# Will this change to a Trainium2 kernel pass its check?

The kernel runs 3 model parts in a row (beit, dsv2, gptneo) on the 8 cores of one Trainium2 chip. It is written with Tile and Bass and kept as a source tree under src/, which a build step joins into one file. The check builds it, runs it in the instruction-level simulator with the race detector on, and compares the outputs with a reference. The source before the change passes.

## The change

~~~diff
--- a/src/common/banks.py
+++ b/src/common/banks.py
@@ -2,6 +2,7 @@
 BANK = 2048
 WIDE = (0, 1, 2, 7)
 TURN = (3, 4)
+HIGH = (3, 4, 5, 6)
 SMALL = (5, 6)
 class Banks:
     def __init__(self, pool):
--- a/src/common/pipes.py
+++ b/src/common/pipes.py
@@ -14,23 +14,30 @@
     return last
 def whole(tile):
     return tile[:] if tile.shape[0] == 128 else tile.tensor.ap()
-def rows(env, name, part, pairs, reads, rows=128):
+def rows(env, name, part, pairs, reads, rows=128, ring=WIDE):
     nc, (pe, act, dve) = env.nc, env.pipes.take()
     chunks = [slice(c, c + 512) for c in range(0, part.shape[1], 512)]
-    banks = [env.ps.take(WIDE, (512,), rows=rows) for _ in chunks]
-    listed, read = [*map(whole, (part, *banks))], [*map(whole, reads)]
+    banks = [env.ps.take(ring, (512,), rows=rows) for _ in chunks]
+    sides = ((nc.vector, nc.vector.tensor_copy, dve), (nc.scalar, nc.scalar.copy, act))
     n = len(chunks)
-    with env.tc.tile_critical(name=name, done={(dve, (n + 1) // 2): listed, (act, n // 2): listed, (pe, n): listed + read}):
+    done = {(sides[i % 2][2], i // 2 + 1): [whole(bank)] for i, bank in enumerate(banks)}
+    done[pe, n] = [*map(whole, reads)]
+    for i in (n - 1, n - 2):
+        done[sides[i % 2][2], i // 2 + 1].append(whole(part))
+    with env.tc.tile_critical(name=name, done=done):
         for i, (cols, bank) in enumerate(zip(chunks, banks)):
             products(nc, bank[:], pairs(cols)).then_inc(pe, 1)
-            engine, copy, done = ((nc.vector, nc.vector.tensor_copy, dve), (nc.scalar, nc.scalar.copy, act))[i % 2]
+            engine, copy, count = sides[i % 2]
             engine.wait_ge(pe, i + 1)
-            copy(part[:, cols], bank[:]).then_inc(done, 1)
-def gated(env, name, hid, sizes, gates, ups, act_func, weights, scratch, reads):
+            copy(part[:, cols], bank[:]).then_inc(count, 1)
+def gated(env, name, hid, sizes, gates, ups, act_func, weights, scratch, reads, weigh):
     nc, (pe, act, dve), count = env.nc, env.pipes.take(), len(sizes)
     banks = [[env.ps.take(WIDE, (128,)) for _ in range(2)] for _ in range(len(WIDE) // 2)]
-    listed = [*map(whole, (hid, *(t for pair in (*banks, *scratch) for t in pair), *reads))]
-    done = {(pe, 2 * count): listed, (act, count): listed, (dve, 2 * count): listed}
+    done = {(pe, 2 * count): [*map(whole, reads)], (act, count): []}
+    for used in (banks, scratch):
+        for m in range(count - len(used), count):
+            done.setdefault((dve, 2 * (m + 1)), []).extend(map(whole, used[m % len(used)]))
+    done[dve, 2 * count].extend(map(whole, (hid, *weigh)))
     with env.tc.tile_critical(name=name, done=done) as section:
         env.mark(name, section)
         for m, n in enumerate(sizes):
--- a/src/dsv2/experts.py
+++ b/src/dsv2/experts.py
@@ -1,4 +1,5 @@
 from src.common import pipes
+from src.common.banks import HIGH
 from src.common.types import ACT, SHARE
 from src.dsv2.config import EXPERT, HID, KT, MT, TT
 SIZES = [min(128, HID - m * 128) for m in range(MT)]
@@ -10,12 +11,12 @@
             return None
         return sb["dsv2.gate" if m * 128 + SIZES[m] <= EXPERT else "dsv2.gate_mixed"][:, here]
     scratch = [(sb[f"dsv2.silu{i}"], sb[f"dsv2.lifted{i}"]) for i in range(3)]
-    hid, reads = sb[f"dsv2.hid{a % 2}"], [acts, *(sb[f"dsv2.{n}"] for n in ("w_gate", "w_up", "gate", "gate_mixed"))]
-    pipes.gated(env, f"dsv2_up{a}", hid, SIZES, block(sb["dsv2.w_gate"]), block(sb["dsv2.w_up"]), ACT.Silu, weight, scratch, reads)
+    hid, reads, weigh = sb[f"dsv2.hid{a}"], (acts, sb["dsv2.w_gate"], sb["dsv2.w_up"]), (sb["dsv2.gate"], sb["dsv2.gate_mixed"])
+    pipes.gated(env, f"dsv2_up{a}", hid, SIZES, block(sb["dsv2.w_gate"]), block(sb["dsv2.w_up"]), ACT.Silu, weight, scratch, reads, weigh)
     yield
 def down(env, a):
-    sb, part, hid, w = env.sb, env.sb[f"dsv2.part{a % 2}"], env.sb[f"dsv2.hid{a % 2}"], env.sb["dsv2.w_down"]
-    pipes.rows(env, f"dsv2_down{a}", part, lambda cols: [(hid[:n, m, :], w[:n, m, cols]) for m, n in enumerate(SIZES)], (hid, w))
+    sb, part, hid, w = env.sb, env.sb[f"dsv2.part{a % 2}"], env.sb[f"dsv2.hid{a}"], env.sb["dsv2.w_down"]
+    pipes.rows(env, f"dsv2_down{a}", part, lambda cols: [(hid[:n, m, :], w[:n, m, cols]) for m, n in enumerate(SIZES)], (hid, w), ring=HIGH)
     yield
     if a == TT - 1:
         env.ex.gather(sb["neo.x_parts"][:], part[128 - SHARE :, :], "R t n -> S (R t) n")
--- a/src/dsv2/finish.py
+++ b/src/dsv2/finish.py
@@ -6,7 +6,7 @@
     nc, sb, y = env.nc, env.sb, env.sb["dsv2.yT"][:, a]
     ps = reduce.columns(env, sb["dsv2.parts"][:, a], KT)
     nc.vector.tensor_tensor(y, ps[:], sb["dsv2.x2T"][:, a], ALU.add)
-    rows = sb["dsv2.y_rows"]
+    rows = sb[f"dsv2.y_rows{a}"]
     yield
     for c in range(0, KT, 8):
         turned = env.ps.take(TURN, (1024,), BF, SHARE)
--- a/src/dsv2/plan.py
+++ b/src/dsv2/plan.py
@@ -37,10 +37,10 @@
     Buf("dsv2.w_gate", (KT, HID), BF, "beit.attention", "neo.cache"),
     Buf("dsv2.w_up", (KT, HID), BF, "beit.attention", "neo.cache"),
     *(Buf(f"dsv2.{n}{i}", (128,), BF, "dsv2.experts", "neo.attention") for n in ("silu", "lifted") for i in range(3)),
-    *(Buf(f"dsv2.hid{i}", (MT, 128), BF, "dsv2.experts", "neo.attention") for i in range(2)),
+    *(Buf(f"dsv2.hid{a}", (MT, 128), BF, "dsv2.experts", "neo.cache") for a in range(TT)),
     Buf("dsv2.w_down", (MT, D), BF, "dsv2.attention", "neo.attention"),
     Buf("dsv2.yT", (TT, KT, SHARE), BF, "dsv2.experts", "end"),
-    Buf("dsv2.y_rows", (D,), BF, "dsv2.experts", "end", SHARE),
+    *(Buf(f"dsv2.y_rows{a}", (D,), BF, "neo.attention", "end", SHARE) for a in range(TT)),
     Buf("dsv2.hT", (8, KH, OWN), BF, "beit.qkv", "dsv2.experts"),
     Buf("dsv2.latT", (8, BLOCKS, OWN), BF, "beit.qkv", "dsv2.attention"),
     Buf("dsv2.parts", (TT, D), BF, "dsv2.attention", "end"),
--- a/src/gptneo/plan.py
+++ b/src/gptneo/plan.py
@@ -4,7 +4,7 @@
 from src.common.types import BF, F32
 from src.gptneo.config import B, D, DH, HEADS, KT, PAIRS, PAST, VECTORS
 BUFS = [
-    *vectors.bufs("neo", VECTORS, "neo.cache", "neo.cache"),
+    *vectors.bufs("neo", VECTORS, "neo.attention", "neo.cache"),
     Buf("neo.k_past", (B, HEADS, DH), BF, "dsv2.norm", "dsv2.experts"),
     Buf("neo.kT", (HEADS, B, PAST), BF, "dsv2.experts", "neo.attention"),
     *(Buf(f"neo.w_{n}", (KT, HEADS * DH), BF, "neo.cache", "neo.attention") for n in "qkv"),
@@ -25,8 +25,8 @@
     Buf("neo.part", (D,), BF, "neo.attention", "end", B),
     Buf("neo.base", (D,), F32, "neo.attention", "end", B),
     Buf("neo.y", (D,), BF, "neo.attention", "end", B),
-    Buf("neo.res", (8, KT, B), BF, "dsv2.attention", "neo.cache"),
-    Buf("neo.x_parts", (D,), BF, "dsv2.attention", "neo.cache"),
+    Buf("neo.res", (8, KT, B), BF, "dsv2.attention", "neo.attention"),
+    Buf("neo.x_parts", (D,), BF, "dsv2.attention", "neo.attention"),
     Buf("neo.parts", (D,), BF, "dsv2.attention", "end"),
 ]
 LANDING = ("neo.res", "neo.x_parts", "neo.parts")
--- a/src/schedule.py
+++ b/src/schedule.py
@@ -82,19 +82,18 @@
         beit_finish.send_first(env)
         env.tc.no_sync_barrier()
         env.phase("dsv2.experts")
-        run_all(neo_cache.run(env))
         U = lambda a: dsv2_experts.up(env, a)
         D, F = (lambda a: dsv2_experts.down(env, a)), (lambda a: dsv2_finish.run(env, a))
-        run_all(U(0))
         rows = lambda t: beit_finish.output(env, t)
-        run_all(D(0))
-        weave(chain(rows(1), rows(3)), chain(rows(2), rows(0)))
+        run_all(U(0), D(0))
+        weave(neo_cache.run(env), chain(rows(1), rows(3)), chain(rows(2), rows(0)))
         env.phase("neo.cache", env.marks["beit.rows"])
         run_all(U(1), U(2), D(2))
         norms.load_tables(env, env.marks["dsv2_up2"])
-        run_all(D(1), F(0))
+        run_all(D(1))
+        env.phase("neo.attention")
+        run_all(F(0))
         weave(neo_norm.run(env), F(2))
-        env.phase("neo.attention")
         run_all(neo_qkv.run(env), F(1), neo_attention.run(env), neo_project.run(env), neo_finish.base(env), neo_finish.run(env))
 def run(env):
     with env.tc.manual_schedule(engines={ENG.PE, ENG.Pool}):
~~~

## Review

The change rewrites the release counts in src/common/pipes.py and moves buffers and phases. What does the present source of src/common/pipes.py show about the sections, their done lists and the engines that wait?

~~~text
$ cat -n src/common/pipes.py | sed -n '1,70p'
1	from src.common.banks import WIDE
2	from src.common.types import ALU
3	SETS = 3
4	class Pipes:
5	    def __init__(self, tc):
6	        self.sets = [[tc.alloc_semaphore(f"pipe{i}_{n}") for n in ("pe", "act", "dve")] for i in range(SETS)]
7	        self.turn = 0
8	    def take(self):
9	        self.turn += 1
10	        return self.sets[self.turn % SETS]
11	def products(nc, out, pairs):
12	    for i, (lhsT, rhs) in enumerate(pairs):
13	        last = nc.tensor.matmul(out, lhsT=lhsT, rhs=rhs, start=i == 0, stop=i == len(pairs) - 1)
14	    return last
15	def whole(tile):
16	    return tile[:] if tile.shape[0] == 128 else tile.tensor.ap()
17	def rows(env, name, part, pairs, reads, rows=128):
18	    nc, (pe, act, dve) = env.nc, env.pipes.take()
19	    chunks = [slice(c, c + 512) for c in range(0, part.shape[1], 512)]
20	    banks = [env.ps.take(WIDE, (512,), rows=rows) for _ in chunks]
21	    listed, read = [*map(whole, (part, *banks))], [*map(whole, reads)]
22	    n = len(chunks)
23	    with env.tc.tile_critical(name=name, done={(dve, (n + 1) // 2): listed, (act, n // 2): listed, (pe, n): listed + read}):
24	        for i, (cols, bank) in enumerate(zip(chunks, banks)):
25	            products(nc, bank[:], pairs(cols)).then_inc(pe, 1)
26	            engine, copy, done = ((nc.vector, nc.vector.tensor_copy, dve), (nc.scalar, nc.scalar.copy, act))[i % 2]
27	            engine.wait_ge(pe, i + 1)
28	            copy(part[:, cols], bank[:]).then_inc(done, 1)
29	def gated(env, name, hid, sizes, gates, ups, act_func, weights, scratch, reads):
30	    nc, (pe, act, dve), count = env.nc, env.pipes.take(), len(sizes)
31	    banks = [[env.ps.take(WIDE, (128,)) for _ in range(2)] for _ in range(len(WIDE) // 2)]
32	    listed = [*map(whole, (hid, *(t for pair in (*banks, *scratch) for t in pair), *reads))]
33	    done = {(pe, 2 * count): listed, (act, count): listed, (dve, 2 * count): listed}
34	    with env.tc.tile_critical(name=name, done=done) as section:
35	        env.mark(name, section)
36	        for m, n in enumerate(sizes):
37	            (gate, up), (silu, lifted) = banks[m % len(banks)], scratch[m % len(scratch)]
38	            if m >= len(banks):
39	                nc.tensor.wait_ge(dve, 2 * (m - len(banks) + 1))
40	            products(nc, gate[:n], gates(m)).then_inc(pe, 1)
41	            products(nc, up[:n], ups(m)).then_inc(pe, 1)
42	            nc.scalar.wait_ge(pe, 2 * m + 1)
43	            if m >= len(scratch):
44	                nc.scalar.wait_ge(dve, 2 * (m - len(scratch) + 1))
45	            nc.scalar.activation(silu[:n], gate[:n], act_func).then_inc(act, 1)
46	            nc.vector.wait_ge(pe, 2 * m + 2)
47	            weight = weights(m)
48	            if weight is None:
49	                nc.vector.tensor_copy(lifted[:n], up[:n]).then_inc(dve, 1)
50	            else:
51	                nc.vector.tensor_tensor(lifted[:n], up[:n], weight[:n], ALU.mult).then_inc(dve, 1)
52	            nc.vector.wait_ge(act, m + 1)
53	            nc.vector.wait_ge(dve, 2 * m + 1)
54	            nc.vector.tensor_tensor(hid[:n, m, :], lifted[:n], silu[:n], ALU.mult).then_inc(dve, 1)
~~~

Lines 17 to 54 show that gated listed all its tiles under all three counters, and that rows listed part and the banks under all three but its reads under pe alone. The change lists tiles under fewer counters, which could lose waits. The hazards are early release of banks in rows and gated, and bank sharing of the new HIGH ring. How does src/common/banks.py place banks?

~~~text
$ cat -n src/common/banks.py | sed -n '1,60p'
1	from src.common.types import F32, P
2	BANK = 2048
3	WIDE = (0, 1, 2, 7)
4	TURN = (3, 4)
5	SMALL = (5, 6)
6	class Banks:
7	    def __init__(self, pool):
8	        self.pool, self.count, self.turn = pool, 0, {}
9	    def take(self, ring, shape, dtype=F32, rows=P):
10	        i = self.turn.get(ring, 0)
11	        self.turn[ring] = (i + 1) % len(ring)
12	        self.count += 1
13	        label = f"bank{ring[i]}_{self.count}"
14	        return self.pool.tile([rows, *shape], dtype, name=label, tag=label, offset=ring[i] * BANK)
~~~

In src/common/banks.py each take makes a new tile with its own tag at offset ring[i] * 2048, so HIGH at 3 to 6 lies on TURN and SMALL banks. For the sequence of the sections and of the phases, what does the present src/schedule.py import, and what does it do before the dsv2.experts phase?

~~~text
$ cat -n src/schedule.py | sed -n '1,80p'
1	from src.beit import attention as beit_attention
2	from src.beit import ffn as beit_ffn
3	from src.beit import finish as beit_finish
4	from src.beit import norm as beit_norm
5	from src.beit import plan as beit_plan
6	from src.beit import project as beit_project
7	from src.beit import qkv as beit_qkv
8	from src.beit.config import ORDER
9	from src.common import norms, warm
10	from src.common.order import chain, pipeline, weave
11	from src.common.order import run as run_all
12	from src.common.types import BF, ENG
13	from src.dsv2 import attention as dsv2_attention
14	from src.dsv2 import experts as dsv2_experts
15	from src.dsv2 import finish as dsv2_finish
16	from src.dsv2 import fold as dsv2_fold
17	from src.dsv2 import hand as dsv2_hand
18	from src.dsv2 import lift as dsv2_lift
19	from src.dsv2 import plan as dsv2_plan
20	from src.dsv2 import project as dsv2_project
21	from src.dsv2 import query as dsv2_query
22	from src.gptneo import attention as neo_attention
23	from src.gptneo import cache as neo_cache
24	from src.gptneo import finish as neo_finish
25	from src.gptneo import norm as neo_norm
26	from src.gptneo import plan as neo_plan
27	from src.gptneo import project as neo_project
28	from src.gptneo import qkv as neo_qkv
29	PHASES = [
30	    "start", "beit.qkv", "beit.attention", "beit.ffn", "dsv2.hand", "dsv2.attention", "dsv2.norm",
31	    "dsv2.experts", "neo.cache", "neo.attention", "end",
32	]
33	def first_half(env):
34	    env.phase("start")
35	    norms.load_tables(env)
36	    warm.spin(env, 34)
37	    env.load_own([*beit_plan.own_loads(env), *dsv2_plan.own_loads(env)])
38	    env.phase("beit.qkv")
39	    with env.ex.open("beit", [env.sb[n] for n in (*beit_plan.LANDING, *dsv2_plan.HANDED)], 12):
40	        weave(beit_norm.run(env), beit_qkv.run(env))
41	        env.phase("beit.attention")
42	        attention = [beit_attention.run(env, t) for t in ORDER]
43	        next(attention[0])
44	        beit_qkv.values(env)
45	        pipeline(attention)
46	        beit_norm.own(env)
47	        beit_project.fold_bias(env)
48	        warm.spin(env, 20)
49	        project = beit_project.run(env, 0)
50	        next(project)
51	        env.stream.issue("w1", env.marks["beit.project0"])
52	        run_all(project, beit_project.run(env, 1))
53	        env.tc.no_sync_barrier()
54	        env.phase("beit.ffn")
55	        env.vec.turn("dsv2")
56	        dsv2_fold.tables(env)
57	        dsv2_fold.run(env)
58	        U = lambda t: beit_ffn.run(env, t)
59	        F = lambda t: beit_finish.run(env, t)
60	        warm.spin(env, 16)
61	        pipeline([U(1), U(2), U(3)])
62	        env.phase("dsv2.hand")
63	        env.stream.issue("w2", env.marks["beit.up1"])
64	        weave(F(1), U(0))
65	        norms.load_tables(env, env.marks["beit.up0.last"])
66	        run_all(F(2), F(3), dsv2_hand.run(env), F(0))
67	        warm.spin(env, 8)
68	def second_half(env):
69	    env.phase("dsv2.attention")
70	    env.landing["dsv2_rows"] = env.nc.dram_tensor("dsv2_rows", [3, 8, 16, 2048], BF)
71	    landing = [*(env.sb[n] for n in (*beit_plan.LANDING_LATE, *dsv2_plan.LANDING, *neo_plan.LANDING)), *env.landing.values()]
72	    with env.ex.open("dsv2", landing, 16):
73	        block = lambda a: chain(dsv2_attention.run(env, a), dsv2_project.run(env, a))
74	        N = lambda a: dsv2_project.norm(env, a)
75	        query, lift = dsv2_query.run(env), dsv2_lift.run(env)
76	        next(query), next(lift)
77	        run_all(lift, query)
78	        env.stream.issue("w3", env.marks["dsv2.lift"])
79	        pipeline([block(0), block(1), block(2)])
80	        env.phase("dsv2.norm")
~~~

To find the files that set memory placement, phases and marks: which lines of src define phase and mark or use env.phase and env.marks, define Buf, or call pipes.rows and pipes.gated?

~~~text
$ grep -rnE 'def phase|def mark|class Buf|pipes\.rows|pipes\.gated|env\.phase|env\.marks|class Env|PHASES|alloc_sbuf|tile_pool' src
src/main.py:24:        env.sb = Arena(stack.enter_context(tc.sbuf_pool(name="arena", bufs=1)), bufs, schedule.PHASES)
src/gptneo/project.py:6:    pipes.rows(env, "neo_project", part, lambda cols: [(mix[:, h * B : (h + 1) * B], w[:, h, cols]) for h in range(HEADS)], (mix, w), B)
src/schedule.py:29:PHASES = [
src/schedule.py:34:    env.phase("start")
src/schedule.py:38:    env.phase("beit.qkv")
src/schedule.py:41:        env.phase("beit.attention")
src/schedule.py:51:        env.stream.issue("w1", env.marks["beit.project0"])
src/schedule.py:54:        env.phase("beit.ffn")
src/schedule.py:62:        env.phase("dsv2.hand")
src/schedule.py:63:        env.stream.issue("w2", env.marks["beit.up1"])
src/schedule.py:65:        norms.load_tables(env, env.marks["beit.up0.last"])
src/schedule.py:69:    env.phase("dsv2.attention")
src/schedule.py:78:        env.stream.issue("w3", env.marks["dsv2.lift"])
src/schedule.py:80:        env.phase("dsv2.norm")
src/schedule.py:84:        env.phase("dsv2.experts")
src/schedule.py:92:        env.phase("neo.cache", env.marks["beit.rows"])
src/schedule.py:94:        norms.load_tables(env, env.marks["dsv2_up2"])
src/schedule.py:97:        env.phase("neo.attention")
src/common/arena.py:5:class Buf(NamedTuple):
src/common/env.py:2:class Env:
src/common/env.py:7:    def mark(self, name, inst):
src/common/env.py:10:    def phase(self, name, gate=None):
src/beit/ffn.py:23:    pipes.rows(env, f"beit_down{t}", part, lambda cols: [(hid[:, m, :], sb["beit.w_down"][:, m, cols]) for m in range(MT)], (hid, sb["beit.w_down"]))
src/dsv2/experts.py:14:    pipes.gated(env, f"dsv2_up{a}", hid, SIZES, block(sb["dsv2.w_gate"]), block(sb["dsv2.w_up"]), ACT.Silu, weight, scratch, reads)
src/dsv2/experts.py:18:    pipes.rows(env, f"dsv2_down{a}", part, lambda cols: [(hid[:n, m, :], w[:n, m, cols]) for m, n in enumerate(SIZES)], (hid, w))
src/dsv2/project.py:7:    pipes.rows(env, f"dsv2_project{a}", part, lambda cols: [(mix[:, a, h, :], w[:, h, cols]) for h in range(HEADS)], (mix, w))
~~~

pipes.gated has one caller and rows has four. The result located Buf at line 5 of src/common/arena.py, with src/main.py handing Arena the phase list. How does the arena choose offsets, and may a buffer whose live range starts in a phase overlap one that ends in an earlier phase?

~~~text
$ cat -n src/common/arena.py | sed -n '1,80p'
1	from random import Random
2	from typing import NamedTuple
3	from src.common.types import F32, P
4	ALIGN = 64
5	class Buf(NamedTuple):
6	    name: str
7	    shape: tuple
8	    dtype: object
9	    first: str
10	    last: str
11	    rows: int = P
12	    @property
13	    def bytes(self):
14	        n = 4 if self.dtype == F32 else 2
15	        for s in self.shape:
16	            n *= s
17	        return -(-n // ALIGN) * ALIGN
18	def fit(order, spans):
19	    offsets, done = {}, []
20	    for b in order:
21	        lo, hi = spans[b.name]
22	        taken = sorted((offsets[o.name], offsets[o.name] + o.bytes) for o in done if spans[o.name][0] <= hi and lo <= spans[o.name][1])
23	        spot = 0
24	        for start, end in taken:
25	            if spot + b.bytes <= start:
26	                break
27	            spot = max(spot, end)
28	        offsets[b.name] = spot
29	        done.append(b)
30	    return offsets, max(offsets[b.name] + b.bytes for b in order)
31	def place(bufs, stages, tries=60):
32	    at = {name: i for i, name in enumerate(stages)}
33	    spans = {b.name: (at[b.first], at[b.last]) for b in bufs}
34	    assert len(spans) == len(bufs), "two buffers of one name"
35	    assert all(lo <= hi for lo, hi in spans.values()), "a span that ends before it begins"
36	    life = {b.name: spans[b.name][1] - spans[b.name][0] + 1 for b in bufs}
37	    draw, best = Random(1), None
38	    for n in range(tries):
39	        blur = 0 if n < 2 else 1.5
40	        weight = {b.name: b.bytes * (life[b.name] if n else 1) * 2 ** draw.uniform(-blur, blur) for b in bufs}
41	        found = fit(sorted(bufs, key=lambda b: (-weight[b.name], b.name)), spans)
42	        if best is None or found[1] < best[1]:
43	            best = found
44	    return best
45	class Arena:
46	    def __init__(self, pool, bufs, stages):
47	        self.pool, self.bufs, self.made = pool, {b.name: b for b in bufs}, {}
48	        self.offsets, self.used = place(bufs, stages)
49	        self.at, self.now = {name: i for i, name in enumerate(stages)}, 0
50	    def __getitem__(self, name):
51	        b = self.bufs[name]
52	        assert self.at[b.first] <= self.now <= self.at[b.last], f"{name} used outside {b.first}..{b.last}"
53	        if name not in self.made:
54	            label = name.replace(".", "_")
55	            self.made[name] = self.pool.tile([b.rows, *b.shape], b.dtype, name=label, tag=label, offset=self.offsets[name])
56	        return self.made[name]
~~~

The arena asserts that a buffer is used inside its phases and that a span does not end before it begins (lines 35 and 52). A refused assertion is a new hazard. The listing of src/schedule.py stopped at line 80, and the lines that the change alters lie between 85 and 97. What is the present order there, and which calls stand behind it to the end of the kernel?

~~~text
$ cat -n src/schedule.py | sed -n '68,110p'
68	def second_half(env):
69	    env.phase("dsv2.attention")
70	    env.landing["dsv2_rows"] = env.nc.dram_tensor("dsv2_rows", [3, 8, 16, 2048], BF)
71	    landing = [*(env.sb[n] for n in (*beit_plan.LANDING_LATE, *dsv2_plan.LANDING, *neo_plan.LANDING)), *env.landing.values()]
72	    with env.ex.open("dsv2", landing, 16):
73	        block = lambda a: chain(dsv2_attention.run(env, a), dsv2_project.run(env, a))
74	        N = lambda a: dsv2_project.norm(env, a)
75	        query, lift = dsv2_query.run(env), dsv2_lift.run(env)
76	        next(query), next(lift)
77	        run_all(lift, query)
78	        env.stream.issue("w3", env.marks["dsv2.lift"])
79	        pipeline([block(0), block(1), block(2)])
80	        env.phase("dsv2.norm")
81	        run_all(N(0), N(1), N(2))
82	        beit_finish.send_first(env)
83	        env.tc.no_sync_barrier()
84	        env.phase("dsv2.experts")
85	        run_all(neo_cache.run(env))
86	        U = lambda a: dsv2_experts.up(env, a)
87	        D, F = (lambda a: dsv2_experts.down(env, a)), (lambda a: dsv2_finish.run(env, a))
88	        run_all(U(0))
89	        rows = lambda t: beit_finish.output(env, t)
90	        run_all(D(0))
91	        weave(chain(rows(1), rows(3)), chain(rows(2), rows(0)))
92	        env.phase("neo.cache", env.marks["beit.rows"])
93	        run_all(U(1), U(2), D(2))
94	        norms.load_tables(env, env.marks["dsv2_up2"])
95	        run_all(D(1), F(0))
96	        weave(neo_norm.run(env), F(2))
97	        env.phase("neo.attention")
98	        run_all(neo_qkv.run(env), F(1), neo_attention.run(env), neo_project.run(env), neo_finish.base(env), neo_finish.run(env))
99	def run(env):
100	    with env.tc.manual_schedule(engines={ENG.PE, ENG.Pool}):
101	        first_half(env)
102	        second_half(env)
~~~

The change moves neo_cache after D(0) and weaves it with beit output, so what banks, tiles and engines does src/gptneo/cache.py use?

~~~text
$ grep -rnE . src/gptneo/cache.py
1:from src.common.types import BF
2:from src.common.banks import TURN
3:from src.gptneo.config import B, HEADS, PAST
4:def run(env):
5:    src, out = env.sb["neo.k_past"], env.sb["neo.kT"]
6:    for h in range(HEADS):
7:        for b in range(0, B, 8):
8:            ps = env.ps.take(TURN, (8, PAST), BF)
9:            for i in range(8):
10:                env.nc.tensor.transpose(ps[:, i, :], src[:, b + i, h, :], env.k["eye"])
11:            yield
12:            env.evac.copy(out[:, h, b : b + 8, :], ps[:])
~~~

Beit output is woven with the moved cache work. What does src/beit/finish.py send, take from the banks and read, and in which order between its yields?

~~~text
$ cat -n src/beit/finish.py | sed -n '1,70p'
1	from src.beit.config import KT, place
2	from src.common import reduce
3	from src.common.banks import TURN
4	from src.common.types import ALU, BF, F32, SHARE
5	def run(env, t):
6	    nc, sb = env.nc, env.sb
7	    ps = reduce.columns(env, sb["beit.parts"][:, t], KT)
8	    y = env.small.tile([128, KT, SHARE], F32, name="y")
9	    nc.vector.tensor_tensor(y[:], ps[:], env.vec.spread("beit.ls_m", SHARE), ALU.mult)
10	    group, own = place(t)
11	    nc.vector.tensor_tensor(sb[f"beit.yT{group}"][:, :, own], y[:], sb["beit.base_m"][:, :, t * SHARE : (t + 1) * SHARE], ALU.add)
12	    yield
13	def send_first(env):
14	    env.ex.gather(env.sb["beit.y0_all"][:], env.sb["beit.yT1"][:], "R p j t -> S p R j t")
15	def output(env, t):
16	    nc, sb, (group, own) = env.nc, env.sb, place(t)
17	    flat, rows = sb[f"beit.y_flat{t % 2}"], sb[f"beit.y_rows{t % 2}"]
18	    every = sb["dsv2.hT"][:, :, :, own] if group == 0 else sb["beit.y0_all"][:]
19	    env.mark("beit.rows", nc.vector.tensor_copy(flat[:].rearrange("p j (r t) -> p r j t", r=8), every))
20	    yield
21	    ps = env.ps.take(TURN, (KT, 128), BF)
22	    for j in range(KT):
23	        nc.tensor.transpose(ps[:, j, :], flat[:, j, :], env.k["eye"])
24	    nc.vector.tensor_copy(rows[:], ps[:].rearrange("p j f -> p (j f)"))
25	    nc.sync.dma_start(env.outs[0][t * 128 : (t + 1) * 128, :], rows[:])
26	    yield
~~~

src/gptneo/cache.py takes a TURN bank at line 8 and copies it after a yield at line 12, while src/beit/finish.py line 21 takes TURN too. Woven, a bank could be retaken before its copy is traced. How does weave in src/common/order.py interleave generators?

~~~text
$ grep -rnE . src/common/order.py
1:from concourse import mybir
2:SYNC, LATER = (
3:    mybir.DependencyInfo(c, mybir.DependencyReason.DATA) for c in (mybir.DependencyClass.Sync, mybir.DependencyClass.NoSync)
4:)
5:def after(tc, late, early, info=SYNC):
6:    tc.add_manual_dep(late, getattr(early.ins, "name", None) or early.name, info)
7:def run(*threads):
8:    for thread in threads:
9:        for _ in thread:
10:            pass
11:def pipeline(threads, lag=1):
12:    active, threads, step = [], list(threads), 0
13:    while active or threads:
14:        if threads and step % lag == 0:
15:            active.insert(0, threads.pop(0))
16:        active = [t for t in active if next(t, active) is not active]
17:        step += 1
18:def weave(*threads):
19:    active = list(threads)
20:    while active:
21:        active = [t for t in active if next(t, active) is not active]
22:def chain(*threads):
23:    for thread in threads:
24:        yield from thread
~~~

weave at lines 18 to 21 resumes each generator once per round in the order given. The moved neo.attention phase now covers neo_norm. Which src lines use neo.res, neo.x_parts or neo.k_past, and is any use left outside its phases?

~~~text
$ grep -rnE 'vec\.turn|env\.vec|neo\.(res|x_parts|k_past|b_o|xT|hT|part|base|kT)"|y_rows|dsv2\.hid|h2T_all|at="|(HID|EXPERT|MT|D|KT|TT|B|PAST|HEADS|SHARE)\b.* = ' src
src/main.py:29:        env.vec = Vectors(env, {"beit": beit_config.VECTORS, "dsv2": dsv2_config.VECTORS, "neo": neo_config.VECTORS})
src/gptneo/norm.py:5:    nc, sb, x = env.nc, env.sb, env.sb["neo.xT"]
src/gptneo/norm.py:6:    env.vec.turn("neo")
src/gptneo/norm.py:7:    ps = reduce.columns(env, sb["neo.x_parts"], KT)
src/gptneo/norm.py:8:    nc.vector.tensor_tensor(x[:], ps[:], sb["neo.res"][:, 7], ALU.add)
src/gptneo/norm.py:10:    yield from norms.columns_layer_norm(env, sb["neo.hT"][:], x[:], x[:], EPS, env.vec.spread("neo.g_a", B), env.vec.spread("neo.b_a", B))
src/gptneo/config.py:2:B, D, HEADS, DH, PAST = 16, 2048, 2, 128, 128
src/gptneo/config.py:3:KT = D // 128
src/gptneo/project.py:4:    sb, part = env.sb, env.sb["neo.part"]
src/gptneo/plan.py:8:    Buf("neo.k_past", (B, HEADS, DH), BF, "dsv2.norm", "dsv2.experts"),
src/gptneo/plan.py:9:    Buf("neo.kT", (HEADS, B, PAST), BF, "dsv2.experts", "neo.attention"),
src/gptneo/plan.py:13:    Buf("neo.b_o", (D,), BF, "neo.cache", "end", B),
src/gptneo/plan.py:14:    Buf("neo.xT", (KT, B), BF, "neo.cache", "neo.attention"),
src/gptneo/plan.py:15:    Buf("neo.hT", (KT, B), BF, "neo.cache", "neo.attention"),
src/gptneo/plan.py:25:    Buf("neo.part", (D,), BF, "neo.attention", "end", B),
src/gptneo/plan.py:26:    Buf("neo.base", (D,), F32, "neo.attention", "end", B),
src/gptneo/plan.py:28:    Buf("neo.res", (8, KT, B), BF, "dsv2.attention", "neo.cache"),
src/gptneo/plan.py:29:    Buf("neo.x_parts", (D,), BF, "dsv2.attention", "neo.cache"),
src/gptneo/plan.py:32:LANDING = ("neo.res", "neo.x_parts", "neo.parts")
src/gptneo/plan.py:39:    out += [Load("neo.k_past", whole, cache(ins["gptneo_k_past"][:, :, :, :]))]
src/gptneo/plan.py:43:    out.append(Load("neo.b_o", whole, ins["gptneo_b_o"][:].partition_broadcast(B)))
src/gptneo/finish.py:11:            nc.tensor.transpose(turned[:, j * 128 : (j + 1) * 128], sb["neo.xT"][:, c + j, :], env.k["eye"])
src/gptneo/finish.py:13:        nc.vector.tensor_tensor(sb["neo.base"][:, cols], turned[:], sb["neo.b_o"][:, cols], ALU.add)
src/gptneo/finish.py:21:        nc.vector.tensor_tensor(sb["neo.y"][:, cols], ps[:], sb["neo.base"][:, cols], ALU.add)
src/gptneo/attention.py:11:        nc.tensor.matmul(sT[:, i : i + 1], lhsT=sb["neo.kT"][:, h, b, :], rhs=q[:, i : i + 1], start=True, stop=True)
src/gptneo/cache.py:5:    src, out = env.sb["neo.k_past"], env.sb["neo.kT"]
src/gptneo/qkv.py:10:            accumulate(nc, ps[:, i, h * B : (h + 1) * B], [(sb[f"neo.w_{n}"][:, j, cols], sb["neo.hT"][:, j, :]) for j in range(KT)])
src/schedule.py:55:        env.vec.turn("dsv2")
src/schedule.py:87:        D, F = (lambda a: dsv2_experts.down(env, a)), (lambda a: dsv2_finish.run(env, a))
src/common/types.py:11:SHARE = P // CORES
src/beit/norm.py:12:    env.vec.turn("beit")
src/beit/norm.py:17:        env.evac.affine(sb["beit.hT"][:, j, :], ps[:], env.vec("beit.g_a", j), env.vec("beit.b_a", j))
src/beit/norm.py:24:    both = env.small.tile([128, KT], env.vec("beit.b_o").dtype, name="bias_scale")
src/beit/norm.py:25:    nc.vector.tensor_tensor(both[:], env.vec("beit.b_o"), env.vec("beit.ls_a"), ALU.mult)
src/beit/config.py:2:T, D, FF = 512, 1024, 4096 // 8
src/beit/config.py:3:HEADS, DH = 2, 64
src/beit/config.py:4:KT, TT, MT = D // 128, T // 128, FF // 128
src/beit/project.py:10:    nc.vector.tensor_copy(b_m[:], env.vec("beit.b_m"))
src/beit/project.py:13:    nc.vector.tensor_tensor(sb["beit.b_up"][:], ps[:], env.vec("beit.b_up"), ALU.add)
src/beit/project.py:19:    spread = lambda name: env.vec.spread(f"beit.{name}", n)
(75 lines in all)
~~~

The cache copies go through env.evac, woven now with beit output; which engines does src/common/evac.py choose, and does it keep any count or semaphore that could block?

~~~text
$ grep -rnE . src/common/evac.py
1:from src.common.types import ACT, ALU
2:class Evac:
3:    def __init__(self, nc):
4:        self.nc, self.turn = nc, 0
5:    def _dve(self):
6:        self.turn ^= 1
7:        return self.turn
8:    def copy(self, out, src):
9:        if self._dve():
10:            self.nc.vector.tensor_copy(out, src)
11:        else:
12:            self.nc.scalar.copy(out, src)
13:    def affine(self, out, src, scale, bias):
14:        if self._dve():
15:            self.nc.vector.tensor_scalar(out, src, scale, bias, ALU.mult, ALU.add)
16:        else:
17:            self.nc.scalar.activation(out, src, ACT.Identity, bias=bias, scale=scale)
~~~

Line 19 of src/common/pipes.py takes its column count from part; for the sizes of hid and the section counts, what values do HID, EXPERT, MT, TT, KT and D have in src/dsv2/config.py?

~~~text
$ grep -rnE = src/dsv2/config.py
2:T, D, HALF = 384, 2048, 1024
3:HEADS, NOPE, ROPE, DV, LORA = 2, 128, 64, 128, 512
4:QW, KVW, LIFTW = HEADS * (NOPE + ROPE), LORA + ROPE, HEADS * (NOPE + DV)
5:EXPERT, SHARED = 704, 176
6:HID = EXPERT + SHARED
7:TT, KH, KT, KL, MT = T // 128, HALF // 128, D // 128, LORA // 128, 7
8:OWN = 48
9:EPS = 1e-6
10:SCALE = 0.093819419
11:SPEC = {
16:VECTORS = [("g_a", "dsv2_g_a", 2 * KH), ("g_c", "dsv2_g_c", KL), ("g_m", "dsv2_g_m", KT)]
~~~

HID is 880, MT 7 and D 2048, so each rows section of the experts has 2048/512 = 4 chunks, equal to the four HIGH banks; arena size stays open. The listed engines are PE and Pool, while the cache copies run on DVE or ACT. Question for the check: does the changed kernel pass with these counts, banks and phases?

## Verdict

1. The change releases tiles at narrower counts, gives D banks 3 to 6, moves neo_cache into the row weave, and enters neo.attention before F(0).
2. Before, pipes.py lines 21 to 33 listed the tiles under all three counters, except the reads of rows, listed under pe alone. Now a rows bank is released after its own copy, and part after the last copy of each engine. For D, 2048/512 = 4 chunks fill four HIGH banks.
3. In gated (MT = 7), lines 52 to 54 make DVE wait for act m+1 before its second increment, so count 2(m+1) covers ACT's gate read and silu write. PE operands end at pe 14. The act counter, now with an empty list, keeps its count.
4. HIGH overlaps TURN and SMALL. Banks.take makes offset tiles.
5. The weave can retake a cache bank before its copy is written. PE then waits for evac.copy on DVE or ACT, outside the manual engines PE and Pool (schedule.py line 100), so likely no cycle arises; this weighs most.
6. The arena assertion (line 52) holds for the uses read: res and x_parts reach neo.attention; k_past ends in dsv2.experts, where the cache still runs.
7. Memory: hid adds 7 * 128 * 2 = 1792 bytes in dsv2.experts and neo.cache, y_rows leaves 2048 * 2 = 4096 there. The packed total and reduce.columns were not read; both stay open but likely fit.

Forecast: passes.

## The check

~~~text
tile_stack_beit_dsv2_gptneo.py: 45 modules, 1344 lines
Relative error of output 0 in the simulator: 3.436e-03
Relative error of output 1 in the simulator: 5.923e-03
Relative error of output 2 in the simulator: 6.467e-03
1 passed
~~~

## What the pass rests on

The check passed, with relative errors of 3.436e-03, 5.923e-03 and 6.467e-03. That shows no race or deadlock in this run, but not which order mattered. Question: if part is listed under the counter of its last chunk alone, so that the other engine's last copy is unlisted, does the check report a race on it?

In rows of src/common/pipes.py, DVE copies the even chunks of part and ACT the odd ones, each raising its own counter. The change lists part under the last count of both. With n - 2 taken out, part is finished at the counter of chunk n - 1 alone. For the even n of D (4 chunks), the send in dsv2_experts.down then no longer waits for the last DVE copy into part. Bank releases are untouched. The race detector should report an unordered read or write of part.

~~~diff
--- a/src/common/pipes.py
+++ b/src/common/pipes.py
@@ -22,7 +22,7 @@
     n = len(chunks)
     done = {(sides[i % 2][2], i // 2 + 1): [whole(bank)] for i, bank in enumerate(banks)}
     done[pe, n] = [*map(whole, reads)]
-    for i in (n - 1, n - 2):
+    for i in (n - 1,):
         done[sides[i % 2][2], i // 2 + 1].append(whole(part))
     with env.tc.tile_critical(name=name, done=done):
         for i, (cols, bank) in enumerate(zip(chunks, banks)):
~~~

Data race: the build likely succeeds and the race detector likely stops the run with RaceCondition on a part buffer, between a DVE copy in a rows section and a later send that reads that buffer.

~~~text
tile_stack_beit_dsv2_gptneo.py: 45 modules, 1344 lines
E   concourse.bass_interp.WorkerRaceCondition: Worker process crashed during simulation: 1 (exit code 1), 2 (exit code 1), 3 (exit code 1), 4 (exit code 1), 5 (exit code 1), 6 (exit code 1), 7 (exit code 1), 8 (exit code 1)
E   Worker 1 raised bass_rust.RaceCondition: Single-core race (core 0)
E   READ(beit_part1_1128) without proper synchronization with prior op WRITE(beit_part1_1128) which is DVE instruction #114, but this READ is only synchronized with DVE instructions through #97.
E   Prior Instruction I-1138 : DVE TensorCopy wait:S[Activation_88]>=46 out=[dt.bfloat16@beit_part1_1128_set:[[1024, 128], [1, 512]]] in=[dt.float32@bank7_56_1129_set:[[512, 128], [1, 512]]]  update:S[pipe1_dve]++1 layer=timed_kernel
E   Current Instruction I-1148 :  PL RemoteDMABroadcastHostgenTriggerAnt wait:S[DMAHOSTGEN3_88]>=16 out=[dt.bfloat16@beit_parts_313_set+1024:[[4096, 128], [1, 1024]]] in=[dt.bfloat16@beit_part1_1128_set:[[1024, 128], [1, 1024]]] contiguous_bytes=2048 remote_sem=186 remote_sem_name=collective_6_88 local_sem_update=SyncUpdate(sync_type='semaphore', id=211, ant_name='DMAHOSTGEN3_88', update_mode='sem-add-imm', update_value=16, update_reg=None) src_stride_d=4194304 src_stride_i=262144 src_stride_j=0 dst_stride_s=4194304 dst_stride_i=262144 dst_stride_j=0 dim_i=16 dim_j=1 dst_shared=False cce=0 cce_dtype=0 replica_group_size=8 port_peer_only=False  layer=timed_kernel
E   Prior WRITE AP: PhysicalAccessPattern(ap=[[1024, 128], [1, 512]], offset=0, dtype=dt.bfloat16, dynamic_ap_info=None, memref='beit_part1_1128', memsetref='beit_part1_1128_set', shape_register=None, bass_ap=None)
E   Current READ AP: PhysicalAccessPattern(ap=[[1024, 16], [1, 1024]], offset=0, dtype=dt.bfloat16, dynamic_ap_info=None, memref='beit_part1_1128', memsetref='beit_part1_1128_set', shape_register=None, bass_ap=None)
E   Shadow view of prior WRITE:269
E   Shadow view of current READ:803
E   Prior Instruction Traceback:
E     File "test_sim_stack_beit_dsv2_gptneo.py", line 1161, in test_tile_stack_beit_dsv2_gptneo
E       _rtest()
E     File "test_sim_stack_beit_dsv2_gptneo.py", line 867, in test_tile_stack_beit_dsv2_gptneo
E       _ret = tile_stack_beit_dsv2_gptneo_kernel(tc, ins, outs)
E     File "src/main.py:32, in tile_stack_beit_dsv2_gptneo_kernel
E       schedule__run(env)
E     File "src/schedule.py:100, in schedule__run
E       schedule__first_half(env)
E     File "src/schedule.py:61, in schedule__first_half
E       common_order__pipeline([U(1), U(2), U(3)])
E     File "src/common/order.py:16, in common_order__pipeline
E       active = [t for t in active if next(t, active) is not active]
E     File "src/beit/ffn.py:9, in beit_ffn__run
E       beit_ffn__down(env, t)
E     File "src/beit/ffn.py:23, in beit_ffn__down
E       common_pipes__rows(env, f"beit_down{t}", part, lambda cols: [(hid[:, m, :], sb["beit.w_down"][:, m, cols]) for m in range(beit_config__MT)], (hid, sb["beit.w_down"]))
E     File "src/common/pipes.py:32, in common_pipes__rows
E       copy(part[:, cols], bank[:]).then_inc(count, 1)
E   Current Instruction Traceback:
E     File "test_sim_stack_beit_dsv2_gptneo.py", line 1161, in test_tile_stack_beit_dsv2_gptneo
E       _rtest()
E     File "test_sim_stack_beit_dsv2_gptneo.py", line 867, in test_tile_stack_beit_dsv2_gptneo
E       _ret = tile_stack_beit_dsv2_gptneo_kernel(tc, ins, outs)
E     File "src/main.py:32, in tile_stack_beit_dsv2_gptneo_kernel
E       schedule__run(env)
E     File "src/schedule.py:100, in schedule__run
E       schedule__first_half(env)
E     File "src/schedule.py:61, in schedule__first_half
E       common_order__pipeline([U(1), U(2), U(3)])
E     File "src/common/order.py:16, in common_order__pipeline
...
E     File "concourse/bass.py", line 830, in remote_dma_broadcast_einops
E   caused by RuntimeError: in instruction I-1148: OpDebugInfo(OpDebugInfoData { op_name: None, tensorizer_id: None, filename: Some("tile_stack_beit_dsv2_gptneo.py"), lineno: Some(137), bass_funcname: Some("common_exchange__Exchange._send"), kernel_name: Some("test_tile_stack_beit_dsv2_gptneo:timed_kernel"), 
E   (The other workers' errors are in this exception's `raised`, and on stderr.)
1 failed
~~~

## Why

In rows of src/common/pipes.py, DVE copies the even chunks of part and ACT the odd ones, each raising its own counter. The change lists each bank under its own copy's count but still lists part under the last count of both engines, and the check passed. With the n - 2 entry removed, the run stopped with RaceCondition: on worker 1 the Pool send read beit_part1 without synchronization with DVE's copy of the first 512 columns in beit_down. The runs do not isolate the dsv2 sections, the HIGH banks, the gated counts, the weave or the phase moves.

In these runs, the sends of part held while part was listed under the final counts of both engines that wrote it, and one failed when part was listed under ACT's count alone.

Read before the verdict: src/common/pipes.py:1-70, src/common/banks.py:1-60, src/schedule.py:1-80, src/common/arena.py:1-80, src/schedule.py:68-110, src/beit/finish.py:1-70.
